# Will this change to a Trainium2 kernel pass its check?

The kernel runs 3 model parts in a row (f5, fnetb, gmlpl) on the 8 cores of one Trainium2 chip. It is written with Tile and Bass and kept as a source tree under src/, which a build step joins into one file. The check builds it, runs it in the instruction-level simulator with the race detector on, and compares the outputs with a reference. The source before the change passes.

## The change

~~~diff
--- a/src/common/consts.py
+++ b/src/common/consts.py
@@ -5,6 +5,7 @@
     Slot("c.idb", (128, 128), BF16, "start", "end"),
     Slot("c.turn", (128, 128), BF16, "start", "f5.qkv"),
     Slot("c.eps", (128, 2), F32, "start", "end"),
+    Slot("c.sel", (128, 320), BF16, "start", "fb.ffn1"),
     Slot("c.avg", (128, 128), F32, "start", "end"),
     Slot("c.dif", (128, 128), F32, "start", "end"),
 ]
@@ -29,10 +30,18 @@
             base=-(shift + odd), pattern=[[-2, 64]], channel_multiplier=1,
         )
     halves(nc, k["c.avg"], k["c.dif"])
+    pick(nc, k["c.sel"])
 def halves(nc, avg, dif):
     nc.gpsimd.memset(avg[:], 0.0)
     nc.gpsimd.memset(dif[:], 0.0)
     for shift in (0, 64, -64):
         band(nc, avg[:], shift, 0.5)
         band(nc, dif[:], shift, 0.5 if shift == 0 else -0.5)
+def pick(nc, sel):
+    nc.gpsimd.memset(sel[:], 0.0)
+    diag = sel[:].rearrange("p (j s) -> p j s", s=80)[:, :, 0:16]
+    for r in range(8):
+        nc.gpsimd.affine_select(
+            out=diag, in_=diag, compare_op=ALU.not_equal, fill=1.0, base=16 * r, pattern=[[0, 4], [1, 16]], channel_multiplier=-1
+        )
 
--- a/src/common/stream.py
+++ b/src/common/stream.py
@@ -4,7 +4,8 @@
     def __init__(self, k):
         self.k, self.turn, self.gate = k, 0, None
         self.sems = [k.tc.alloc_semaphore(f"load{i}") for i in range(RING)]
-    def load(self, slot, parts):
+    def load(self, slot, parts, queue=None):
+        queue = queue or self.k.nc.sync
         sem = self.sems[self.turn % RING]
         self.turn += 1
         with self.k.tc.tile_critical(done={(sem, 16 * len(parts)): [self.k[slot]]}):
@@ -12,7 +13,7 @@
                 until(self.k, self.k.tc.active_crit_inst, self.gate)
                 self.gate = None
             for out, in_ in parts:
-                self.k.nc.sync.dma_start(out=out, in_=in_).then_inc(sem, 16)
+                queue.dma_start(out=out, in_=in_).then_inc(sem, 16)
     def hold(self, inst):
         self.gate = inst
 
--- a/src/f5/attend.py
+++ b/src/f5/attend.py
@@ -42,21 +42,29 @@
     k.nc.vector.tensor_tensor(out=k["f5.mix"][cut], in0=num, in1=rec, op=ALU.mult)
 def run(k):
     small, wide = BankRing(k.arena, (0, 1)), BankRing(k.arena, (4, 6), 2)
-    for m in range(3):
-        maxima(k, UNITS[0], m, small)
+    tiles = [(unit, m) for unit in UNITS for m in range(3)]
+    def ahead(i):
+        if i < len(tiles):
+            maxima(k, *tiles[i], small)
+    accs, steps = {}, [(u, r) for u in range(4) for r in range(3)]
+    for i in range(3):
+        ahead(i)
     row(k, UNITS[0], small)
-    for i, unit in enumerate(UNITS):
-        acc, ahead = k.arena.bank(2 + i % 2)[:, 0, :HALF], UNITS[i + 1] if i < 3 else None
-        for r in range(3):
-            scores(k, unit, 2 * r, wide)
-            if ahead:
-                maxima(k, ahead, r, small)
-            if r:
-                mix(k, unit, 2 * r - 2, acc)
-        if ahead:
-            row(k, ahead, small)
-        mix(k, unit, 4, acc)
-        normalize(k, unit, acc)
+    ahead(3)
+    for i, (u, r) in enumerate(steps):
+        scores(k, UNITS[u], 2 * r, wide)
+        if r == 0:
+            accs[u] = k.arena.bank(2 + u % 2)[:, 0, :HALF]
+        ahead(4 + i)
+        if i:
+            v, s = steps[i - 1]
+            mix(k, UNITS[v], 2 * s, accs[v])
+        if r == 1 and u < 3:
+            row(k, UNITS[u + 1], small)
+        if r == 1 and u > 0:
+            normalize(k, UNITS[u - 1], accs[u - 1])
+    mix(k, UNITS[3], 4, accs[3])
+    normalize(k, UNITS[3], accs[3])
     k.tables.swap(ACT.Sqrt)
     k.exchange.scatter([(k["f5.all"][:], k["f5.mix"][:], "R p (S t) -> S p R t")])
 
--- a/src/f5/front.py
+++ b/src/f5/front.py
@@ -7,7 +7,6 @@
     for q in range(6):
         angles.spread(k, q)
     consts.rest(k)
-    blank(k)
     norm1.stats(k, 1)
     norm1.scales(k, 0)
     mod.matvec(k, ps, range(0, 4))
@@ -19,6 +18,7 @@
     norm1.scales(k, 2)
     mod.matvec(k, ps, range(4, 8))
     mod.send(k, ps)
+    blank(k)
     k.exchange.ready(k["f5.all"][:])
     norm1.flip(k, 1)
     norm1.center(k, 2)
--- a/src/f5/load.py
+++ b/src/f5/load.py
@@ -9,7 +9,7 @@
         pool.dma_start(out=k["f5.cs"][:, i, :, :], in_=ins[f"f5_{name}"].rearrange("(q p) e -> p q e", p=128))
     x = ins["f5_x"].rearrange("(q p) d -> q p d", p=128)
     for q in range(TILES):
-        k.stream.load(f"f5.x{q}", [(k[f"f5.x{q}"][:], x[q])])
+        k.stream.load(f"f5.x{q}", [(k[f"f5.x{q}"][:], x[q])], k.nc.scalar)
         if q < 4:
             W_MOD.load(k, ins["f5_w_mod"], [q])
     parts = [ins[f"f5_w_{name}"].rearrange("(k p) n -> p k n", p=128) for name in "qkv"]
--- a/src/fnetb/config.py
+++ b/src/fnetb/config.py
@@ -1,12 +1,15 @@
 from src.common.weights import Matrix
 T, D, H = 512, 768, 3072
 OWN, HALF = 64, 384
-KD, KH = D // 128, H // 128
-HH = H // 2
+HC = H // 8
+KD, KC = D // 128, HC // 128
 W_COS = Matrix("fb.cosd", KD, 2, HALF)
 W_SIN = Matrix("fb.sind", KD, 2, HALF)
-W_UP = [Matrix(f"fb.wup{n}.", KD, 6, 512) for n in range(2)]
-W_DOWN = [Matrix(f"fb.wdown{n}.", KH, 2, HALF) for n in range(2)]
+W_UP = [Matrix(f"fb.wup{n}.", KD, 1, HC) for n in range(2)]
+W_DOWN = [Matrix(f"fb.wdown{n}.", KC, 2, HALF) for n in range(2)]
 NORMS = ("a0", "b0", "a1", "b1")
+ALL = ("core_a", "core_b", "hbm")
 SHARDS = {}
+for _n in range(2):
+    SHARDS |= {f"fnetb_w_m{_n}up": (None, ALL), f"fnetb_b_m{_n}up": (ALL,), f"fnetb_w_m{_n}down": (ALL, None)}
 
--- a/src/fnetb/ffn.py
+++ b/src/fnetb/ffn.py
@@ -1,49 +1,44 @@
-from src.common import bias
-from src.common.arena import BF16
+from src.common.arena import BF16, BankRing
 from src.common.ctx import ACT, ALU
-from src.common.pe import transpose
-from src.fnetb.config import HALF, HH, KD, KH, W_DOWN, W_UP
-def enter(k):
+from src.common.pe import accumulate, transpose
+from src.fnetb.config import HALF, KC, KD, W_DOWN, W_UP
+def spread(k):
     tr = k.arena.bank(6, 1, BF16)[:, 0, :].rearrange("p (k t) -> p k t", t=128)
     for c in range(3):
         transpose(k, tr[:, c, :], k["fb.xa"][:, 128 * c : 128 * c + 128])
-    k.nc.vector.tensor_copy(out=k["fb.x1T"][:], in_=tr[:, :3, :])
-def up(k, n, b):
-    ps = k.arena.bank(b)[:, 0, :]
-    for i in range(KD + 1):
-        for h in range(2):
-            if i == 0:
-                lhs, rhs = bias.pair(k, f"fb.up{n}", 64, HH * h + 512 * b, 512)
-            else:
-                side, c = divmod(i - 1, 3)
-                lhs, rhs = k["fb.x1T"][:, c, 64 * side : 64 * side + 64], W_UP[n].view(k, i - 1, 3 * h + b)
-            k.nc.tensor.matmul(ps[64 * h : 64 * h + 64, :], lhsT=lhs, rhs=rhs, start=i == 0, stop=i == KD)
-    k.tables.activate(k["fb.hid"][:, b, :], ps, ACT.Gelu_apprx_tanh)
-def flip(k, b):
-    tr = k.arena.bank(6 + b % 2, 1, BF16)[:, 0, :].rearrange("p (k t) -> p k t", t=128)
-    for q in range(4):
-        transpose(k, tr[:, q, :], k["fb.hid"][:, b, 128 * q : 128 * q + 128])
-    k.nc.vector.tensor_copy(out=k["fb.hidT"][:, 4 * b : 4 * b + 4, :], in_=tr[:, :4, :])
-def down(k, n, b, ps):
-    tiles = [KH // 2 * side + i for i in range(4 * b, 4 * b + 4) for side in range(2)]
-    for t in tiles:
-        side, i = divmod(t, KH // 2)
+    out = k["fb.x1T"][:].rearrange("p (h c) t -> p h c t", h=2)
+    k.nc.vector.tensor_copy(out=out, in_=tr[:, :3, :].rearrange("p c (h t) -> p h c t", h=2))
+    k.exchange.gather([(k["fb.hT"][:], k["fb.x1T"][:], "R p k t -> S p k (R t)")])
+def up(k, n, m):
+    ps = k.arena.bank(m)[:, 0, :]
+    accumulate(k, ps, [(W_UP[n].view(k, t, 0)[:, 128 * m : 128 * m + 128], k["fb.hT"][:, t, :]) for t in range(KD)])
+    out = k["fb.hid"][:, m, :].rearrange("p (j r i) -> p r j i", j=4, r=8)
+    col = KC * n + m
+    k.tables.activate(out, ps.rearrange("p (r j i) -> p r j i", r=8, j=4), ACT.Gelu_apprx_tanh, bias=k["fb.cols"][:, col : col + 1])
+def down(k, n, j, ring):
+    ps = ring.next()
+    for h in range(2):
+        accumulate(k, ps[:, h, :HALF], [(k["fb.hid"][:, m, 128 * j : 128 * j + 128], W_DOWN[n].view(k, m, h)) for m in range(KC)])
+    out = k["fb.part"][:, j, :].rearrange("p (h c) -> p h c", h=2)
+    if j % 2:
+        k.nc.vector.tensor_copy(out=out, in_=ps[:, :, :HALF])
+    else:
+        k.nc.scalar.copy(out=out, in_=ps[:, :, :HALF])
+def collect(k):
+    k.exchange.scatter([(k["fb.recv"][:], k["fb.part"][:], "R (S i) j c -> S (R i) j c")], i=16)
+    ps = k.arena.bank(3)[:, 0, :HALF]
+    for j in range(4):
         for h in range(2):
             k.nc.tensor.matmul(
-                ps[64 * h : 64 * h + 64, :], lhsT=k["fb.hidT"][:, i, 64 * side : 64 * side + 64], rhs=W_DOWN[n].view(k, t, h),
-                start=t == 0, stop=t == KH - 1,
+                ps[64 * h : 64 * h + 64, :], lhsT=k["c.sel"][:, 64 * j : 64 * j + 64], rhs=k["fb.recv"][:, j, HALF * h : HALF * h + HALF],
+                start=j == 0, stop=j == 3,
             )
+    k.nc.vector.tensor_tensor(out=k["fb.z"][:], in0=ps, in1=k["fb.res"][:], op=ALU.add)
 def run(k, n):
-    up(k, n, 0)
-    up(k, n, 1)
-    flip(k, 0)
-    up(k, n, 2)
+    for m in range(KC):
+        up(k, n, m)
     k.tables.swap(ACT.Sqrt)
-    flip(k, 1)
-    ps = k.arena.bank(3)[:, 0, :HALF]
-    down(k, n, 0, ps)
-    flip(k, 2)
-    down(k, n, 1, ps)
-    down(k, n, 2, ps)
-    k.nc.vector.tensor_tensor(out=k["fb.z"][:], in0=ps, in1=k["fb.res"][:], op=ALU.add)
+    ring = BankRing(k.arena, (4, 6), 2)
+    for j in range(4):
+        down(k, n, j, ring)
 
--- a/src/fnetb/load.py
+++ b/src/fnetb/load.py
@@ -1,19 +1,19 @@
-from src.common import bias
 from src.common.ctx import ALU
-from src.fnetb.config import HALF, NORMS, W_COS, W_DOWN, W_SIN, W_UP
+from src.common.rows import load_rows
+from src.fnetb.config import HALF, KC, NORMS, W_COS, W_DOWN, W_SIN, W_UP
 def fourier(k):
     W_COS.load(k, k.ins["fnetb_cos_d"])
     W_SIN.load(k, k.ins["fnetb_sin_d"])
-def up(k, n):
+def weights(k, n):
     W_UP[n].load(k, k.ins[f"fnetb_w_m{n}up"])
-def down(k, n, half):
-    count = W_DOWN[n].count // 2
-    W_DOWN[n].load(k, k.ins[f"fnetb_w_m{n}down"], range(count * half, count * half + count))
+    W_DOWN[n].load(k, k.ins[f"fnetb_w_m{n}down"])
 def rows(k):
+    pool = k.nc.gpsimd
     for c, name in enumerate(("cos", "sin")):
         for j in range(4):
             at = 64 * c + 16 * j
-            k.nc.gpsimd.dma_start(out=k["fb.ct"][at : at + 16, :], in_=k.own_rows(k.ins[f"fnetb_{name}_t"], 128 * j, 16))
+            pool.dma_start(out=k["fb.ct"][at : at + 16, :], in_=k.own_rows(k.ins[f"fnetb_{name}_t"], 128 * j, 16))
+    load_rows(k, k["fb.rows"], [(KC * n, k.ins[f"fnetb_b_m{n}up"][:]) for n in range(2)], pool)
 def halves(k, tile, vec):
     for h in range(2):
         k.nc.gpsimd.dma_start(out=tile[64 * h : 64 * h + 64, :], in_=vec[HALF * h : HALF * h + HALF].partition_broadcast(64))
@@ -24,9 +24,6 @@
             halves(k, k[f"fb.g_{name}"], ins[f"fnetb_g_{name}"])
             halves(k, k[f"fb.b_{name}"], ins[f"fnetb_b_{name}"])
         halves(k, k["fb.bdown"][:, n, :], ins[f"fnetb_b_m{n}down"])
-def biases(k):
-    for n in range(2):
-        bias.load(k, f"fb.up{n}", 1 + n, 0, k.ins[f"fnetb_b_m{n}up"][:], k.nc.gpsimd)
 def sums(k):
     for n in range(2):
         k.nc.gpsimd.tensor_tensor(out=k["fb.bb"][:, n, :], in0=k[f"fb.b_a{n}"][:], in1=k["fb.bdown"][:, n, :], op=ALU.add)
--- a/src/fnetb/mix.py
+++ b/src/fnetb/mix.py
@@ -1,18 +1,18 @@
 from src.common.arena import BF16
 from src.common.ctx import ALU
 from src.common.pe import accumulate, transpose
-from src.fnetb.config import HALF, KD, W_COS, W_SIN
+from src.common.rows import columns
+from src.fnetb.config import HALF, KC, KD, W_COS, W_SIN
 def prepare(k):
     ps = k.arena.bank(4, 1, BF16)[:, 0, :].rearrange("p (j c) -> p j c", c=128)
     for j in range(4):
         transpose(k, ps[:, j, :], k["fb.ct"][:, 128 * j : 128 * j + 128])
     k.nc.vector.tensor_copy(out=k["fb.cst"][:, :, 0:64], in_=ps[:, :4, 0:64])
     k.nc.vector.tensor_scalar_mul(k["fb.cst"][:, :, 64:128], ps[:, :4, 64:128], -1.0)
+    columns(k, k["fb.cols"], k["fb.rows"], 2 * KC, 5)
 def tokens(k, n, c):
     ps = k.arena.bank(c % 4)[:, 0, :128]
-    done = accumulate(k, ps, [(k[f"fb.x{n}"][:, j, 128 * c : 128 * c + 128], k["fb.cst"][:, j, :]) for j in range(4)])
-    if c == 0:
-        k.stream.hold(done)
+    accumulate(k, ps, [(k[f"fb.x{n}"][:, j, 128 * c : 128 * c + 128], k["fb.cst"][:, j, :]) for j in range(4)])
     if c % 2:
         k.nc.vector.tensor_copy(out=k["fb.ab"][:, c, :], in_=ps)
     else:
--- a/src/fnetb/plan.py
+++ b/src/fnetb/plan.py
@@ -1,30 +1,30 @@
 from src.common.arena import BF16, F32, Slot
-from src.fnetb.config import HALF, KD, NORMS, W_COS, W_DOWN, W_SIN, W_UP
+from src.fnetb.config import HALF, KC, KD, NORMS, W_COS, W_DOWN, W_SIN, W_UP
 SLOTS = [
-    *W_COS.slots("f5.attend", "fb.mix1"),
-    *W_SIN.slots("f5.attend", "fb.mix1"),
-    Slot("fb.ct", (128, 512), BF16, "f5.attend", "f5.down"),
+    *W_COS.slots("f5.proj", "fb.mix1"),
+    *W_SIN.slots("f5.proj", "fb.mix1"),
+    Slot("fb.ct", (128, 512), BF16, "f5.attend", "f5.hand"),
     Slot("fb.cst", (128, 4, 128), BF16, "f5.down", "fb.mix1"),
-    Slot("fb.bdown", (128, 2, HALF), BF16, "f5.attend", "fb.down1"),
-    *[Slot(f"fb.{v}_{n}", (128, HALF), BF16, "f5.attend", "fb.down1") for v in "gb" for n in NORMS],
-    *W_UP[0].slots("f5.proj", "fb.up0"),
-    *W_DOWN[0].slots("fb.mix0", "fb.down0"),
-    *W_UP[1].slots("fb.mix0", "fb.up1"),
-    *W_DOWN[1].slots("fb.mix1", "fb.down1"),
+    Slot("fb.rows", (2 * KC, 128), BF16, "f5.attend", "f5.hand"),
+    Slot("fb.cols", (128, 2 * KC), F32, "f5.down", "fb.ffn1"),
+    Slot("fb.bdown", (128, 2, HALF), BF16, "f5.proj", "fb.ffn1"),
+    *[Slot(f"fb.{v}_{n}", (128, HALF), BF16, "f5.proj", "fb.ffn1") for v in "gb" for n in NORMS],
+    *[s for n in range(2) for s in W_UP[n].slots("f5.proj", f"fb.ffn{n}") + W_DOWN[n].slots("f5.proj", f"fb.ffn{n}")],
     *[Slot(f"fb.x{n}", (128, 4, 768), BF16, first, last) for n, first, last in ((0, "f5.attend", "g.in"), (1, "f5.hand", "fb.mix1"))],
     Slot("fb.own", (128, HALF), F32, "f5.hand", "fb.mix1"),
     Slot("fb.ab", (128, KD, 128), BF16, "fb.mix0", "fb.mix1"),
-    Slot("fb.z", (128, HALF), F32, "fb.mix0", "fb.down1"),
-    Slot("fb.stat", (128, 16), F32, "fb.mix0", "fb.down1"),
-    Slot("fb.xn", (128, HALF), BF16, "fb.mix0", "fb.down1"),
-    Slot("fb.xg", (128, HALF), F32, "fb.mix0", "fb.down1"),
-    Slot("fb.xa", (128, HALF), BF16, "fb.mix0", "fb.down1"),
-    Slot("fb.res", (128, HALF), F32, "fb.mix0", "fb.down1"),
-    Slot("fb.bb", (128, 2, HALF), F32, "f5.proj", "fb.down1"),
-    Slot("fb.x1T", (128, 3, 128), BF16, "fb.up0", "fb.up1"),
-    Slot("fb.hid", (128, 3, 512), BF16, "fb.up0", "fb.up1"),
-    Slot("fb.hidT", (128, 12, 128), BF16, "fb.up0", "fb.down1"),
-    Slot("fb.x2", (128, HALF), BF16, "fb.down0", "g.in"),
-    Slot("fb.out", (128, 2, 768), BF16, "fb.down0", "g.out"),
+    Slot("fb.z", (128, HALF), F32, "fb.mix0", "fb.ffn1"),
+    Slot("fb.stat", (128, 16), F32, "fb.mix0", "fb.ffn1"),
+    Slot("fb.xg", (128, HALF), F32, "fb.mix0", "fb.ffn1"),
+    Slot("fb.xa", (128, HALF), BF16, "fb.mix0", "fb.ffn1"),
+    Slot("fb.res", (128, HALF), F32, "fb.mix0", "fb.ffn1"),
+    Slot("fb.bb", (128, 2, HALF), F32, "f5.proj", "fb.ffn1"),
+    Slot("fb.x1T", (128, KD, 64), BF16, "fb.mix0", "fb.ffn1"),
+    Slot("fb.hT", (128, KD, 512), BF16, "f5.hand", "fb.ffn1"),
+    Slot("fb.hid", (128, KC, 512), BF16, "fb.ffn0", "fb.ffn1"),
+    Slot("fb.part", (128, 4, 768), BF16, "fb.ffn0", "fb.ffn1"),
+    Slot("fb.recv", (128, 4, 768), BF16, "fb.mix0", "fb.ffn1"),
+    Slot("fb.x2", (128, HALF), BF16, "fb.ffn0", "g.in"),
+    Slot("fb.out", (128, 2, 768), BF16, "fb.mix1", "g.out"),
 ]
 
--- a/src/gmlpl/plan.py
+++ b/src/gmlpl/plan.py
@@ -1,19 +1,19 @@
 from src.common.arena import BF16, F32, Slot
 from src.gmlpl.config import CH, KC, KD, N_ROWS, W_OUT, W_U, W_V
 SLOTS = [
-    *W_U.slots("fb.mix1", "g.in"),
-    *W_V.slots("fb.mix1", "g.in"),
-    *W_OUT.slots("fb.mix1", "g.out"),
-    Slot("g.rows", (32, 128), BF16, "fb.mix0", "fb.mix1"),
-    Slot("g.cols", (128, N_ROWS), F32, "fb.down0", "g.out"),
-    Slot("g.wp", (128, 2, 256), BF16, "fb.mix0", "fb.mix1"),
-    Slot("g.wpT", (128, 2, 256), BF16, "fb.down0", "g.out"),
-    Slot("g.small", (1, 1024), F32, "fb.mix0", "fb.mix1"),
-    Slot("g.smallb", (1, 1024), BF16, "fb.mix0", "fb.mix1"),
-    Slot("g.ones", (128, 1), BF16, "fb.down0", "fb.mix1"),
-    Slot("g.add", (128, KC, 256), F32, "fb.down0", "g.out"),
-    Slot("g.bout", (128, 128), BF16, "fb.mix0", "g.out"),
-    Slot("g.x", (128, 2, 768), BF16, "fb.down0", "g.out"),
+    *W_U.slots("f5.up", "g.in"),
+    *W_V.slots("f5.up", "g.in"),
+    *W_OUT.slots("f5.up", "g.out"),
+    Slot("g.rows", (32, 128), BF16, "f5.proj", "fb.mix1"),
+    Slot("g.cols", (128, N_ROWS), F32, "fb.ffn0", "g.out"),
+    Slot("g.wp", (128, 2, 256), BF16, "f5.proj", "fb.mix1"),
+    Slot("g.wpT", (128, 2, 256), BF16, "fb.ffn0", "g.out"),
+    Slot("g.small", (1, 1024), F32, "f5.proj", "fb.mix1"),
+    Slot("g.smallb", (1, 1024), BF16, "f5.proj", "fb.mix1"),
+    Slot("g.ones", (128, 1), BF16, "fb.ffn0", "fb.mix1"),
+    Slot("g.add", (128, KC, 256), F32, "fb.ffn0", "g.out"),
+    Slot("g.bout", (128, 128), BF16, "f5.proj", "g.out"),
+    Slot("g.x", (128, 2, 768), BF16, "fb.ffn0", "g.out"),
     Slot("g.x8", (128, 2, 1024), BF16, "g.in", "g.out"),
     Slot("g.stat", (128, 2, 32), F32, "g.in", "g.out"),
     Slot("g.xn", (128, 2, 768), BF16, "g.in", "g.in"),
@@ -21,14 +21,14 @@
     Slot("g.v", (128, 2, CH), F32, "g.in", "g.out"),
     Slot("g.uT", (128, KC, 256), BF16, "g.in", "g.out"),
     Slot("g.bn", (128, 2, 6), F32, "g.in", "g.in"),
-    Slot("g.bns", (128, 2, 8, 6), F32, "fb.up1", "g.out"),
+    Slot("g.bns", (128, 2, 8, 6), F32, "fb.mix1", "g.out"),
     Slot("g.vn", (128, 2, CH), BF16, "g.out", "g.out"),
     Slot("g.side", (128, KC, 256), F32, "g.out", "g.out"),
     Slot("g.gated", (128, KC, 256), BF16, "g.out", "g.out"),
     Slot("g.part", (128, 2, 1024), BF16, "g.out", "g.out"),
-    Slot("g.parts", (128, 8, 2, 128), BF16, "fb.up1", "g.out"),
+    Slot("g.parts", (128, 8, 2, 128), BF16, "fb.mix1", "g.out"),
     Slot("g.res", (128, 2, 128), F32, "g.out", "g.out"),
     Slot("g.y", (128, 2, 128), BF16, "g.out", "g.out"),
-    Slot("g.out", (128, 2, 1024), BF16, "fb.up1", "end"),
+    Slot("g.out", (128, 2, 1024), BF16, "fb.mix1", "end"),
 ]
 
--- a/src/gmlpl/position.py
+++ b/src/gmlpl/position.py
@@ -2,12 +2,14 @@
 from src.common.pe import transpose
 from src.common.rows import columns
 from src.gmlpl.config import CH, KC, N_ROWS
+def mask(k):
+    wp = k["g.wp"]
+    k.nc.gpsimd.affine_select(
+        out=wp[:], in_=wp[:], compare_op=ALU.is_ge, fill=0.0, base=0, pattern=[[128, 2], [-1, 256]], channel_multiplier=1
+    )
 def prepare(k):
     nc, wp, wpT = k.nc, k["g.wp"], k["g.wpT"]
     columns(k, k["g.cols"], k["g.rows"], N_ROWS, 7)
-    nc.gpsimd.affine_select(
-        out=wp[:], in_=wp[:], compare_op=ALU.is_ge, fill=0.0, base=0, pattern=[[128, 2], [-1, 256]], channel_multiplier=1
-    )
     ps = k.arena.bank(6, 1, wp.dtype)[:, 0, :512].rearrange("p (s t) -> p s t", s=2)
     for t in range(2):
         for s in range(2):
--- a/src/main.py
+++ b/src/main.py
@@ -2,9 +2,10 @@
 from src import schedule
 from src.common.ctx import Ctx
 from src.f5 import config as f5
+from src.fnetb import config as fnetb
 from src.gmlpl import config as gmlpl
 def input_shard_spec() -> dict[str, tuple]:
-    return {**f5.SHARDS, **gmlpl.SHARDS}
+    return {**f5.SHARDS, **fnetb.SHARDS, **gmlpl.SHARDS}
 def tile_stack_f5_fnetb_gmlpl_kernel(tc, ins, outs) -> None:
     nc = tc.nc
     k = Ctx(tc, nc, ins, outs)
--- a/src/schedule.py
+++ b/src/schedule.py
@@ -15,7 +15,7 @@
 from src.gmlpl import load as g_load
 from src.gmlpl import plan as g_plan
 ORDER = ["start", "f5.front", "f5.qkv", "f5.attend", "f5.proj", "f5.up", "f5.down", "f5.hand"]
-ORDER += [f"fb.{stage}{n}" for n in range(2) for stage in ("mix", "up", "down")] + ["fb.hand", "g.in", "g.out", "end"]
+ORDER += ["fb.mix0", "fb.ffn0", "fb.mix1", "fb.ffn1", "g.in", "g.out", "end"]
 SLOTS = consts.SLOTS + bias.SLOTS + plan.SLOTS + fb_plan.SLOTS + g_plan.SLOTS
 ENGINES = {getattr(mybir.EngineType, name) for name in ("PE", "Activation", "DVE", "Pool", "SP")}
 def run(k):
@@ -34,45 +34,43 @@
     front.run(k)
     load.second(k)
     load.biases(k)
-    fb_load.biases(k)
     g_load.biases(k)
     load.small(k)
     qkv.run(k, BankRing(k.arena, range(7)))
+    fb_load.rows(k)
     attend.run(k)
     k.exchange.ready(k["fb.x0"][:], k["f5.side"][:], k["f5.low"][:], sends=2)
-    fb_load.rows(k)
     proj.gates(k)
     proj.run(k)
+    fb_load.fourier(k)
+    fb_load.weights(k, 0)
     fb_load.vectors(k)
-    fb_load.fourier(k)
-    fb_load.up(k, 0)
+    g_load.small(k)
+    fb_load.sums(k)
+    position.mask(k)
     ffn.run(k)
+    fb_load.weights(k, 1)
+    g_load.weights(k)
     fb_hand.enter(k)
     hand.gather(k)
-    k.exchange.ready(k["fb.x1"][:])
-    fb_load.sums(k)
+    k.exchange.ready(k["fb.hT"][:])
     fb_mix.prepare(k)
 def fnetb(k):
     for n in range(2):
         fb_mix.run(k, n)
+        fb_norm.run(k, f"a{n}", k["fb.xa"][:], k["fb.res"][:], k["fb.bb"][:, n, :])
+        fb_ffn.spread(k)
+        k.exchange.ready(k["fb.recv"][:])
+        fb_ffn.run(k, n)
+        fb_ffn.collect(k)
         if n == 0:
-            fb_load.down(k, 0, 0)
-            fb_load.down(k, 0, 1)
-            fb_load.up(k, 1)
-            g_load.small(k)
-        else:
-            fb_load.down(k, 1, 0)
-            fb_load.down(k, 1, 1)
-            g_load.weights(k)
-        fb_norm.run(k, f"a{n}", k["fb.xa"][:], k["fb.res"][:], k["fb.bb"][:, n, :])
-        fb_ffn.enter(k)
-        fb_ffn.run(k, n)
-        if n == 0:
+            k.exchange.ready(k["fb.x1"][:])
             fb_norm.run(k, "b0", k["fb.x2"][:], k["fb.own"][:], k["fb.b_b0"][:])
             fb_hand.again(k)
-            k.exchange.ready(k["g.x"][:], k["fb.out"][:], sends=2)
+            k.exchange.ready(k["fb.hT"][:])
             position.prepare(k)
         else:
+            k.exchange.ready(k["g.x"][:], k["fb.out"][:], sends=2)
             fb_norm.run(k, "b1", k["fb.x2"][:])
             fb_hand.leave(k)
             fb_hand.gather(k)
~~~

## Review

The change rewrites the fnetb feed-forward, the slot lifetimes and the exchange calls. How does src/common/arena.py place slots, compare first and last stages, and hand out PSUM banks?

~~~text
$ cat -n src/common/arena.py | sed -n '1,72p'
1	import random
2	from dataclasses import dataclass
3	from concourse import mybir
4	F32, BF16 = mybir.dt.float32, mybir.dt.bfloat16
5	SBUF_BYTES = 206 * 1024
6	BANK_BYTES = 2048
7	WIDTH = {F32: 4, BF16: 2}
8	@dataclass(frozen=True)
9	class Slot:
10	    name: str
11	    shape: tuple
12	    dtype: object
13	    first: str
14	    last: str
15	    @property
16	    def nbytes(self):
17	        size = WIDTH[self.dtype]
18	        for n in self.shape[1:]:
19	            size *= n
20	        return -(-size // 32) * 32
21	def pack(slots, index):
22	    at, done = {}, []
23	    for s in slots:
24	        lo, hi = index[s.first], index[s.last]
25	        spot = 0
26	        for a, b in sorted((a, b) for a, b, i, j in done if i <= hi and lo <= j):
27	            if spot + s.nbytes <= a:
28	                break
29	            spot = max(spot, b)
30	        if spot + s.nbytes > SBUF_BYTES:
31	            return None
32	        at[s.name] = spot
33	        done.append((spot, spot + s.nbytes, lo, hi))
34	    return at
35	def place(slots, order):
36	    index = {stage: i for i, stage in enumerate(order)}
37	    for i, stage in enumerate(order):
38	        live = sum(s.nbytes for s in slots if index[s.first] <= i <= index[s.last])
39	        assert live <= SBUF_BYTES, f"{stage} needs {live} bytes of {SBUF_BYTES}"
40	    for seed in range(400):
41	        noise = random.Random(seed)
42	        span = {s.name: (index[s.last] - index[s.first] + 1) * (1 + (noise.random() if seed else 0)) for s in slots}
43	        at = pack(sorted(slots, key=lambda s: (-span[s.name], -s.nbytes)), index)
44	        if at:
45	            return at
46	    raise AssertionError("no packing found: shorten the life of some slots")
47	class Arena:
48	    def __init__(self, sbuf, psum, slots, order):
49	        self.sbuf, self.psum = sbuf, psum
50	        self.slots = {s.name: s for s in slots}
51	        assert len(self.slots) == len(slots), "two slots have the same name"
52	        self.at = place(slots, order)
53	        self.live = {}
54	    def __getitem__(self, name):
55	        if name not in self.live:
56	            self.live[name] = self.fresh(name)
57	        return self.live[name]
58	    def fresh(self, name):
59	        s, flat = self.slots[name], name.replace(".", "_")
60	        self.live[name] = self.sbuf.tile(list(s.shape), s.dtype, name=flat, tag=flat, offset=self.at[name])
61	        return self.live[name]
62	    def bank(self, first, count=1, dtype=F32):
63	        name = f"bank{first}_{count}_{'f' if dtype == F32 else 'h'}"
64	        shape = [128, count, BANK_BYTES // WIDTH[dtype]]
65	        return self.psum.tile(shape, dtype, name=name, tag=name, offset=first * BANK_BYTES)
66	class BankRing:
67	    def __init__(self, arena, firsts, count=1):
68	        self.arena, self.firsts, self.count, self.turn = arena, list(firsts), count, 0
69	    def next(self, dtype=F32):
70	        first = self.firsts[self.turn % len(self.firsts)]
71	        self.turn += 1
72	        return self.arena.bank(first, self.count, dtype)
~~~

src/common/arena.py lines 21 to 34 let slots share bytes when their stages do not meet. In what order do the stages run in src/schedule.py before the change, and where is the arena told that a stage starts or ends?

~~~text
$ cat -n src/schedule.py | sed -n '1,80p'
1	from concourse import mybir
2	from src.common import bias, consts
3	from src.common.arena import Arena, BankRing
4	from src.common.exchange import Exchange
5	from src.common.stream import Stream
6	from src.common.tables import Tables
7	from src.f5 import attend, ffn, front, hand, load, plan, proj, qkv
8	from src.fnetb import ffn as fb_ffn
9	from src.fnetb import hand as fb_hand
10	from src.fnetb import load as fb_load
11	from src.fnetb import mix as fb_mix
12	from src.fnetb import norm as fb_norm
13	from src.fnetb import plan as fb_plan
14	from src.gmlpl import inner, outer, position
15	from src.gmlpl import load as g_load
16	from src.gmlpl import plan as g_plan
17	ORDER = ["start", "f5.front", "f5.qkv", "f5.attend", "f5.proj", "f5.up", "f5.down", "f5.hand"]
18	ORDER += [f"fb.{stage}{n}" for n in range(2) for stage in ("mix", "up", "down")] + ["fb.hand", "g.in", "g.out", "end"]
19	SLOTS = consts.SLOTS + bias.SLOTS + plan.SLOTS + fb_plan.SLOTS + g_plan.SLOTS
20	ENGINES = {getattr(mybir.EngineType, name) for name in ("PE", "Activation", "DVE", "Pool", "SP")}
21	def run(k):
22	    with k.tc.sbuf_pool(name="arena", bufs=1) as sbuf, k.tc.psum_pool(name="banks", bufs=1) as psum:
23	        k.arena = Arena(sbuf, psum, SLOTS, ORDER)
24	        k.exchange, k.stream, k.tables = Exchange(k.tc), Stream(k), Tables(k)
25	        with k.tc.manual_schedule(engines=ENGINES):
26	            f5(k)
27	            fnetb(k)
28	            gmlpl(k)
29	def f5(k):
30	    consts.identity(k)
31	    load.first(k)
32	    k.exchange.ready(k["f5.modrows"][:])
33	    bias.clear(k)
34	    front.run(k)
35	    load.second(k)
36	    load.biases(k)
37	    fb_load.biases(k)
38	    g_load.biases(k)
39	    load.small(k)
40	    qkv.run(k, BankRing(k.arena, range(7)))
41	    attend.run(k)
42	    k.exchange.ready(k["fb.x0"][:], k["f5.side"][:], k["f5.low"][:], sends=2)
43	    fb_load.rows(k)
44	    proj.gates(k)
45	    proj.run(k)
46	    fb_load.vectors(k)
47	    fb_load.fourier(k)
48	    fb_load.up(k, 0)
49	    ffn.run(k)
50	    fb_hand.enter(k)
51	    hand.gather(k)
52	    k.exchange.ready(k["fb.x1"][:])
53	    fb_load.sums(k)
54	    fb_mix.prepare(k)
55	def fnetb(k):
56	    for n in range(2):
57	        fb_mix.run(k, n)
58	        if n == 0:
59	            fb_load.down(k, 0, 0)
60	            fb_load.down(k, 0, 1)
61	            fb_load.up(k, 1)
62	            g_load.small(k)
63	        else:
64	            fb_load.down(k, 1, 0)
65	            fb_load.down(k, 1, 1)
66	            g_load.weights(k)
67	        fb_norm.run(k, f"a{n}", k["fb.xa"][:], k["fb.res"][:], k["fb.bb"][:, n, :])
68	        fb_ffn.enter(k)
69	        fb_ffn.run(k, n)
70	        if n == 0:
71	            fb_norm.run(k, "b0", k["fb.x2"][:], k["fb.own"][:], k["fb.b_b0"][:])
72	            fb_hand.again(k)
73	            k.exchange.ready(k["g.x"][:], k["fb.out"][:], sends=2)
74	            position.prepare(k)
75	        else:
76	            fb_norm.run(k, "b1", k["fb.x2"][:])
77	            fb_hand.leave(k)
78	            fb_hand.gather(k)
79	            k.exchange.ready(k["g.bns"][:])
80	def gmlpl(k):
~~~

In src/schedule.py, lines 17 to 19 build the stage order and the slot list, and line 23 hands both to the arena. The changed weights rest on src/common, of which only the arena was shown. What do the lines of src/common/weights.py say?

~~~text
$ grep -rnE . src/common/weights.py
1:from dataclasses import dataclass
2:from src.common.arena import BF16, Slot
3:@dataclass(frozen=True)
4:class Matrix:
5:    name: str
6:    tiles: int
7:    blocks: int
8:    width: int
9:    @property
10:    def count(self):
11:        return (self.tiles + 1) // 2
12:    def slots(self, first, last, later=None):
13:        shape, n = (128, self.blocks, 2, self.width), self.count
14:        return [Slot(f"{self.name}{s}", shape, BF16, (later or first) if 2 * s >= n else first, last) for s in range(n)]
15:    def load(self, k, src, which=None):
16:        src = src.rearrange("(t p) (b n) -> t p b n", p=128, b=self.blocks)
17:        for s in which if which is not None else range(self.count):
18:            slot = f"{self.name}{s}"
19:            mine = range(2 * s, min(2 * s + 2, self.tiles))
20:            k.stream.load(slot, [(k[slot][:, :, t % 2, :], src[t]) for t in mine])
21:    def view(self, k, t, block):
22:        return k[f"{self.name}{t // 2}"][:, block, t % 2, :]
~~~

The change gives the stream a queue argument and removes one call to hold in the fnetb mixing. What is the whole of src/common/stream.py, with the ring size?

~~~text
$ grep -rnE . src/common/stream.py
1:from src.common.order import until
2:RING = 10
3:class Stream:
4:    def __init__(self, k):
5:        self.k, self.turn, self.gate = k, 0, None
6:        self.sems = [k.tc.alloc_semaphore(f"load{i}") for i in range(RING)]
7:    def load(self, slot, parts):
8:        sem = self.sems[self.turn % RING]
9:        self.turn += 1
10:        with self.k.tc.tile_critical(done={(sem, 16 * len(parts)): [self.k[slot]]}):
11:            if self.gate is not None:
12:                until(self.k, self.k.tc.active_crit_inst, self.gate)
13:                self.gate = None
14:            for out, in_ in parts:
15:                self.k.nc.sync.dma_start(out=out, in_=in_).then_inc(sem, 16)
16:    def hold(self, inst):
17:        self.gate = inst
~~~

src/common/stream.py cycles ten semaphores per load. Open hazards: one row buffer overwritten early in src/f5/attend.py, ten semaphores shared by two queues, stages of slots. Which buffers do maxima, row, scores, mix and normalize write and read?

~~~text
$ cat -n src/f5/attend.py | sed -n '1,61p'
1	from src.common.arena import BankRing
2	from src.common.ctx import ACT, ALU, AX
3	from src.f5.config import HALF, SCALE, TILES
4	UNITS = [(h, th) for h in range(2) for th in range(2)]
5	def maxima(k, unit, m, ring):
6	    (h, th), nc = unit, k.nc
7	    cut = slice(HALF * th + 128 * m, HALF * th + 128 * m + 128)
8	    for j in range(2):
9	        ps = ring.next()[:, 0, :HALF]
10	        nc.tensor.matmul(ps, lhsT=k[f"f5.q{h}"][:, cut], rhs=k[f"f5.k{h}"][:, HALF * j : HALF * j + HALF], start=True, stop=True)
11	        nc.vector.tensor_reduce(out=k["f5.max"][:, 2 * h + th, m, j : j + 1], in_=ps, axis=AX.X, op=ALU.max)
12	def row(k, unit, ring):
13	    (h, th), nc = unit, k.nc
14	    at = 2 * h + th
15	    nc.vector.tensor_reduce(out=k["f5.maxb"][:, at, :], in_=k["f5.max"][:, at, :, :], axis=AX.X, op=ALU.max)
16	    ps = ring.next()
17	    for m in range(3):
18	        nc.tensor.matmul(
19	            ps[64:65, 0, 128 * m : 128 * m + 128], lhsT=k["f5.maxb"][:, at, m : m + 1], rhs=k["c.idb"][:], start=True, stop=True
20	        )
21	    nc.scalar.copy(out=k[f"f5.q{h}"][64:65, HALF * th : HALF * th + HALF], in_=ps[64:65, 0, :HALF])
22	def scores(k, unit, r, ring):
23	    (h, th), nc = unit, k.nc
24	    ps = ring.next()
25	    for j in range(2):
26	        keys = k[f"f5.k{h}"][:, 128 * (r + j) : 128 * (r + j) + 128]
27	        nc.tensor.matmul(ps[:, j, :HALF], lhsT=keys, rhs=k[f"f5.q{h}"][:, HALF * th : HALF * th + HALF], start=True, stop=True)
28	    k.tables.activate(k[f"f5.p{th}"][:, r : r + 2, :], ps[:, :, :HALF], ACT.Exp, scale=SCALE)
29	def mix(k, unit, r, acc):
30	    h, th = unit
31	    for j in range(2):
32	        k.nc.tensor.matmul(
33	            acc, lhsT=k["f5.v"][:, r + j, h, :], rhs=k[f"f5.p{th}"][:, r + j, :], start=r + j == 0, stop=r + j == TILES - 1
34	        )
35	def normalize(k, unit, acc):
36	    h, th = unit
37	    num, den = (acc[64 * x : 64 * x + 64, :] for x in ((0, 1) if h == 0 else (1, 0)))
38	    cut = (slice(64 * h, 64 * h + 64), slice(HALF * th, HALF * th + HALF))
39	    rec = k["f5.sum"][cut]
40	    k.tables.activate(rec, den, ACT.Ln)
41	    k.tables.activate(rec, rec, ACT.Exp, scale=-1.0)
42	    k.nc.vector.tensor_tensor(out=k["f5.mix"][cut], in0=num, in1=rec, op=ALU.mult)
43	def run(k):
44	    small, wide = BankRing(k.arena, (0, 1)), BankRing(k.arena, (4, 6), 2)
45	    for m in range(3):
46	        maxima(k, UNITS[0], m, small)
47	    row(k, UNITS[0], small)
48	    for i, unit in enumerate(UNITS):
49	        acc, ahead = k.arena.bank(2 + i % 2)[:, 0, :HALF], UNITS[i + 1] if i < 3 else None
50	        for r in range(3):
51	            scores(k, unit, 2 * r, wide)
52	            if ahead:
53	                maxima(k, ahead, r, small)
54	            if r:
55	                mix(k, unit, 2 * r - 2, acc)
56	        if ahead:
57	            row(k, ahead, small)
58	        mix(k, unit, 4, acc)
59	        normalize(k, unit, acc)
60	    k.tables.swap(ACT.Sqrt)
61	    k.exchange.scatter([(k["f5.all"][:], k["f5.mix"][:], "R p (S t) -> S p R t")])
~~~

src/common/stream.py gives turn modulo ten as the semaphore, so the number and order of loads decide the sharing. How many loads does src/f5/load.py issue, and in which order?

~~~text
$ cat -n src/f5/load.py | sed -n '1,30p'
1	from src.common import bias
2	from src.common.rows import load_rows
3	from src.f5.config import SEG, TILES, W_DOWN, W_MOD, W_O, W_UP
4	def first(k):
5	    ins, pool = k.ins, k.nc.gpsimd
6	    parts = [(0, ins["f5_cond"][0, :]), (8, ins["f5_b_mod"][:])] + [(56 + i, ins[f"f5_b_{n}"][:]) for i, n in enumerate("qkv")]
7	    load_rows(k, k["f5.rows"], parts, pool)
8	    for i, name in enumerate(("cos", "sin")):
9	        pool.dma_start(out=k["f5.cs"][:, i, :, :], in_=ins[f"f5_{name}"].rearrange("(q p) e -> p q e", p=128))
10	    x = ins["f5_x"].rearrange("(q p) d -> q p d", p=128)
11	    for q in range(TILES):
12	        k.stream.load(f"f5.x{q}", [(k[f"f5.x{q}"][:], x[q])])
13	        if q < 4:
14	            W_MOD.load(k, ins["f5_w_mod"], [q])
15	    parts = [ins[f"f5_w_{name}"].rearrange("(k p) n -> p k n", p=128) for name in "qkv"]
16	    k.stream.load("f5.wqkv", [(k["f5.wqkv"][:, i, :, :], part) for i, part in enumerate(parts)])
17	def second(k):
18	    W_O.load(k, k.ins["f5_w_o"])
19	    W_UP.load(k, k.ins["f5_w_up"])
20	    W_DOWN.load(k, k.ins["f5_w_down"])
21	def small(k):
22	    for b in range(TILES):
23	        rows = k["f5.own"][16 * SEG[b] : 16 * SEG[b] + 16, :]
24	        k.nc.gpsimd.dma_start(out=rows, in_=k.own_rows(k.ins["f5_x"], 128 * b, 16))
25	def biases(k):
26	    at = 0
27	    for name in ("o", "up", "down"):
28	        vec = k.ins[f"f5_b_{name}"]
29	        bias.load(k, f"f5.{name}", 0, at, vec[:], k.nc.gpsimd)
30	        at += vec.shape[0]
~~~

src/f5/load.py lines 11 to 16 give turn 0 to f5.x0 and a later turn to f5.wqkv, with x moved to the scalar queue; f5.max is kept per unit, and row in src/f5/attend.py writes each q row segment once. src/common/arena.py compares stage indices of first and last, and the change renames several stages. Which slots does src/f5/plan.py declare, with which sizes, first stages and last stages?

~~~text
$ cat -n src/f5/plan.py | sed -n '1,54p'
1	from src.common.arena import BF16, F32, Slot
2	from src.f5.config import HALF, KD, KH, OWN, T, TILES, W_DOWN, W_MOD, W_O, W_UP
3	SLOTS = [
4	    Slot("f5.rows", (64, 128), BF16, "start", "f5.front"),
5	    Slot("f5.cols", (128, 64), F32, "f5.front", "f5.qkv"),
6	    *W_MOD.slots("start", "f5.front"),
7	    *[Slot(f"f5.x{q}", (128, 1024), BF16, "start", "f5.front") for q in range(TILES)],
8	    Slot("f5.wqkv", (128, 3, KD, 128), BF16, "start", "f5.qkv"),
9	    Slot("f5.cs", (128, 2, TILES, 32), BF16, "start", "f5.front"),
10	    Slot("f5.own", (OWN, 1024), BF16, "f5.front", "f5.proj"),
11	    *W_O.slots("f5.qkv", "f5.proj"),
12	    *W_UP.slots("f5.qkv", "f5.up"),
13	    *W_DOWN.slots("f5.qkv", "f5.down"),
14	    Slot("f5.silu", (128, 3, KD), F32, "f5.front", "f5.front"),
15	    Slot("f5.silub", (128, KD), BF16, "f5.front", "f5.front"),
16	    Slot("f5.modrow", (1, 768), F32, "f5.front", "f5.front"),
17	    Slot("f5.modrows", (48, 128), F32, "start", "f5.front"),
18	    Slot("f5.mod", (128, 48), F32, "f5.front", "f5.down"),
19	    Slot("f5.scale", (128, 2, KD), F32, "f5.front", "f5.up"),
20	    Slot("f5.shiftb", (128, KD), BF16, "f5.front", "f5.qkv"),
21	    Slot("f5.gate", (OWN, 2, 1024), F32, "f5.qkv", "f5.down"),
22	    Slot("f5.stat", (128, TILES, 24), F32, "f5.front", "f5.front"),
23	    Slot("f5.xn", (128, 3, 1024), BF16, "f5.front", "f5.front"),
24	    Slot("f5.hT", (128, KD, T), BF16, "f5.front", "f5.qkv"),
25	    Slot("f5.spread", (128, TILES, 2, 128), BF16, "f5.front", "f5.front"),
26	    Slot("f5.cosT", (128, 2, T), BF16, "f5.front", "f5.qkv"),
27	    Slot("f5.wf", (128, 3, KD, 128), BF16, "f5.qkv", "f5.qkv"),
28	    Slot("f5.bqkv", (128, 3), F32, "f5.qkv", "f5.qkv"),
29	    Slot("f5.bv", (128, 128), F32, "f5.qkv", "f5.qkv"),
30	    Slot("f5.raw", (128, 2, T), BF16, "f5.qkv", "f5.qkv"),
31	    Slot("f5.rot", (128, 2, 2, HALF), BF16, "f5.qkv", "f5.qkv"),
32	    Slot("f5.q0", (128, T), BF16, "start", "f5.attend"),
33	    Slot("f5.q1", (128, T), BF16, "start", "f5.attend"),
34	    Slot("f5.k0", (128, T), BF16, "start", "f5.attend"),
35	    Slot("f5.k1", (128, T), BF16, "start", "f5.attend"),
36	    Slot("f5.v", (128, TILES, 2, 128), BF16, "start", "f5.attend"),
37	    Slot("f5.max", (128, 4, 3, 2), F32, "f5.attend", "f5.attend"),
38	    Slot("f5.maxb", (128, 4, 3), BF16, "f5.attend", "f5.attend"),
39	    Slot("f5.p0", (128, TILES, HALF), BF16, "f5.attend", "f5.attend"),
40	    Slot("f5.p1", (128, TILES, HALF), BF16, "f5.attend", "f5.attend"),
41	    Slot("f5.sum", (128, T), F32, "f5.attend", "f5.attend"),
42	    Slot("f5.mix", (128, T), BF16, "f5.attend", "f5.proj"),
43	    Slot("f5.all", (128, 8, OWN), BF16, "f5.front", "f5.proj"),
44	    Slot("f5.t", (OWN, 1024), F32, "f5.proj", "f5.down"),
45	    Slot("f5.xa", (OWN, 1024), F32, "f5.proj", "f5.down"),
46	    Slot("f5.stat2", (OWN, 24), F32, "f5.proj", "f5.up"),
47	    Slot("f5.xn2", (OWN, 1024), BF16, "f5.proj", "f5.up"),
48	    Slot("f5.h2T", (128, KD, OWN), BF16, "f5.up", "f5.up"),
49	    Slot("f5.hid", (OWN, 2048), BF16, "f5.up", "f5.down"),
50	    Slot("f5.hidT", (128, KH, OWN), BF16, "f5.up", "f5.down"),
51	    Slot("f5.y", (OWN, 1024), BF16, "f5.down", "fb.mix0"),
52	    Slot("f5.side", (128, 4, 256), BF16, "f5.attend", "g.in"),
53	    Slot("f5.low", (128, 2, 1024), BF16, "f5.attend", "g.in"),
54	]
~~~

f5.x and f5.wqkv may share a load semaphore across queues if TILES is six. What values do TILES and the matrix sizes have in src/f5/config.py?

~~~text
$ grep -rnE . src/f5/config.py
1:from src.common.weights import Matrix
2:T, D, HEADS, HD, H = 768, 1024, 16, 64, 2048
3:KD, KH = D // 128, H // 128
4:TILES = T // 128
5:OWN = T // 8
6:SEG = (4, 5, 0, 1, 2, 3)
7:SCALE = 0.125
8:HALF = T // 2
9:W_MOD = Matrix("f5.wmod", KD, 2, 384)
10:W_O = Matrix("f5.wo", KD, 2, 512)
11:W_UP = Matrix("f5.wup", KD, 4, 512)
12:W_DOWN = Matrix("f5.wdown", KH, 2, 512)
13:SHIFT1, SCALE1, GATE1, SHIFT2, SCALE2, GATE2 = range(6)
14:SHARDS = {
15:    "f5_w_mod": (None, ("core_a", "core_b", "hbm")),
16:    "f5_w_q": (None, ("core_a", "core_b", "hbm")),
17:    "f5_w_k": (None, ("core_a", "core_b", "hbm")),
18:    "f5_w_v": (None, ("core_a", "core_b", "hbm")),
19:    "f5_b_q": (("core_a", "core_b", "hbm"),),
20:    "f5_b_k": (("core_a", "core_b", "hbm"),),
21:    "f5_b_v": (("core_a", "core_b", "hbm"),),
22:}
~~~

The pages on Tile may state what happens when one semaphore is used again in a later critical section on another queue. Which lines in docs/ speak of tile_critical and its done argument?

~~~text
$ grep -rnE 'tile_critical|semaphore race|sem.*(reus|recycl|same queue|another queue)' docs
(library or docs, not printed)
~~~

The search pointed to lines 118 to 140 of docs/trainium-docs/programming-models/02-tile.md for critical sections, and src/f5/config.py gives T 768 and TILES six. Ten loads therefore precede f5.wqkv, which reuses the semaphore of f5.x0. What does the page from line 116 say of increments on a reused semaphore under done?

~~~text
$ cat -n docs/trainium-docs/programming-models/02-tile.md | sed -n '114,172p'
(library or docs, not printed)
~~~

The page says that under done= values count from the section entry and an increment made by the body waits for the count of the earlier section on that listed semaphore, which closes the reuse of the f5.x0 semaphore by f5.wqkv. The early g weights now press on memory. What sizes does src/gmlpl/config.py hold?

~~~text
$ grep -rnE 'Slot\(|Matrix\(|= .*(//|[0-9])|SHARDS|core_|def |load|memset' src/gmlpl/config.py
2:T, D, H = 256, 1024, 3072
3:CH = H // 8
4:KD = D // 128
5:KC = CH // 128
6:W_U = Matrix("g.wu", KD, 1, CH)
7:W_V = Matrix("g.wv", KD, 1, CH)
8:W_OUT = Matrix("g.wout", KC, 2, 512)
9:SHARDS = {
10:    "gmlpl_g_s0": (("core_a", "core_b", "hbm"),),
11:    "gmlpl_b_s0": (("core_a", "core_b", "hbm"),),
12:    "gmlpl_w_out0": (("core_a", "core_b", "hbm"), None),
13:    "gmlpl_b_out0": (("core_a", "core_b", "hbm"),),
15:ROWS = {"g_a0": (0, 8), "b_a0": (8, 8), "g_s0": (16, 3), "b_s0": (19, 3), "b_in0": (22, 3)}
16:N_ROWS = 25
~~~

Bias rows for fb.up0 and fb.up1 are no longer loaded, while src/common/bias.py still sets the shared tile. What slots and lifetimes does src/common/bias.py declare, and what do clear, load and pair touch?

~~~text
$ grep -rnE . src/common/bias.py
1:from src.common.arena import BF16, Slot
2:ROWS = {}
3:SLOTS = [Slot("c.bias", (128, 4096), BF16, "start", "end")]
4:def clear(k):
5:    k.nc.vector.memset(k["c.bias"][:], 0.0)
6:def load(k, name, row, at, vec, engine):
7:    ROWS[name] = (row, at)
8:    engine.dma_start(out=k["c.bias"][row : row + 1, at : at + vec.shape[0]], in_=vec.unsqueeze(0))
9:def pair(k, name, tokens, first, count):
10:    row, at = ROWS[name]
11:    return k["c.idb"][:, row : row + 1].broadcast_to([128, tokens]), k["c.bias"][:, at + first : at + first + count]
~~~

Memory terms in f5.up stay below 210944 bytes by the printed sizes, with src/common/bias.py adding 8192. Still unread are the packing result, the scatter over source partitions and the bf16 tolerance. Does the check on the changed kernel show a pass?

## Verdict

1. The change shards the fnetb feed-forward over eight cores, lengthens some slot lives and shortens others, loads f5.x on the scalar queue and pipelines attention across units.
2. Load semaphores: TILES is six, so f5.wqkv is the eleventh load and reuses the semaphore of f5.x0 across queues. The Tile page says of sections with done= that an increment made by the body waits for the previous section's count on a listed semaphore; this closes it. The change also removes the hold call in tokens.
3. Attention: row(u+1) runs at step (u,1), after its third maxima; f5.max and f5.maxb are indexed per unit and q row 64 per segment. f5.p alternates with th. Bank 2+u%2 returns at (u+2,0), after normalize(u) at (u+1,1). This closes the attention hazard.
4. f5.up sums to about 196,000 of 210,944 bytes; a packing by first fit likely exists, but stays unproved.
5. Values: c.sel fills column 80j+i where p%16 equals i, matching the 64j slices and the (R i) order of fb.recv. The bias columns match KC*n+m.
6. Weighing most: packing, and whether the scatter over source partitions and bf16 partial sums are accepted. These remain open, and likely come out well.

Forecast: passes.

## The check

~~~text
tile_stack_f5_fnetb_gmlpl.py: 39 modules, 1218 lines
Relative error of output 0 in the simulator: 2.487e-03
Relative error of output 1 in the simulator: 4.100e-03
Relative error of output 2 in the simulator: 5.654e-03
1 passed
~~~

## What the pass rests on

The check printed 1 passed, with relative errors of 2.487e-03, 4.100e-03 and 5.654e-03, so packing, scatter and rounding all came out. In src/f5/attend.py the lead of four tiles puts all three maxima of a unit before its row. Does the check fail if that lead is cut to three, and with what message?

In src/f5/attend.py the row of unit u+1 is reduced at step i = 3u+1, and line 15 reads its six entries of f5.max, two for each m. The call ahead(4 + i) reaches tile 3u+5 there, which is the third one (m = 2) of unit u+1. With ahead(3 + i) that step reaches tile 3u+4, so the reduction reads f5.max[:, 1, 2, :] for unit 1 before any maxima wrote it. In the program that read stands before the write, so the check should report a bad read.

~~~diff
--- a/src/f5/attend.py
+++ b/src/f5/attend.py
@@ -55,7 +55,7 @@
         scores(k, UNITS[u], 2 * r, wide)
         if r == 0:
             accs[u] = k.arena.bank(2 + u % 2)[:, 0, :HALF]
-        ahead(4 + i)
+        ahead(3 + i)
         if i:
             v, s = steps[i - 1]
             mix(k, UNITS[v], 2 * s, accs[v])
~~~

Likely a bad read: the simulator should stop at the tensor_reduce of row in src/f5/attend.py line 15, calling f5.max uninitialized or potentially conflicting, on the cores that get there, with no deadlock and no race.

~~~text
tile_stack_f5_fnetb_gmlpl.py: 39 modules, 1218 lines
E   concourse.bass_interp.WorkerFailure: Worker process crashed during simulation: 1 (exit code 1), 2 (exit code 1), 3 (exit code 1), 4 (exit code 1), 5 (exit code 1), 6 (exit code 1), 7 (exit code 1), 8 (exit code 1)
E   Worker 1 raised RuntimeError: Attempt to read data for sbuf tensor f5_max_735 (id: 70) accessed memory that's potentially conflicting with
E     - f5_rows_114 (debug: Some(OpDebugInfo(OpDebugInfoData { op_name: None, tensorizer_id: None, filename: Some("tile_stack_f5_fnetb_gmlpl.py"), lineno: Some(83), bass_funcname: Some("common_arena__Arena.fresh"), kernel_name: Some("test_tile_stack_f5_fnetb_gmlpl:timed_kernel"), 
E    [len(self.mem_ids) = 166]
E   caused by RuntimeError: in instruction I-789: OpDebugInfo(OpDebugInfoData { op_name: None, tensorizer_id: None, filename: Some("tile_stack_f5_fnetb_gmlpl.py"), lineno: Some(278), bass_funcname: Some("f5_attend__row"), kernel_name: Some("test_tile_stack_f5_fnetb_gmlpl:timed_kernel"), 
E   (The other workers' errors are in this exception's `raised`, and on stderr.)
1 failed
~~~

## Why

In src/f5/attend.py, row reduces the f5.max entries of one unit, two for each of its three maxima. In the changed loop, ahead(4+i) at step i=3u+1 issues the m=2 maxima of unit u+1 before the row of that unit, and the check passed. With ahead(3+i), the row of unit 1 stood before its m=2 maxima, and worker 1 stopped in f5_attend__row on a read of f5_max reported as potentially conflicting with f5_rows. This bears out the maxima order alone; the runs do not isolate the slot lifetimes, the shared load semaphores or the fb.hT and fb.recv exchanges. Here the check passed where each row followed all three maxima of its unit, and failed where the row of unit 1 preceded its third.

Read before the verdict: src/common/arena.py:1-72, src/schedule.py:1-80, src/f5/attend.py:1-61, src/f5/load.py:1-30, src/f5/plan.py:1-54, docs/trainium-docs/programming-models/02-tile.md:114-172.
